# Will this change to a Trainium2 kernel pass its check?

The kernel runs 3 model parts in a row (qwen306, citri, f5) on the 8 cores of one Trainium2 chip. It is written with Tile and Bass and kept as a source tree under src/, which a build step joins into one file. The check builds it, runs it in the instruction-level simulator with the race detector on, and compares the outputs with a reference. The source before the change passes.

## The change

~~~diff
--- a/src/common/stream.py
+++ b/src/common/stream.py
@@ -1,10 +1,22 @@
 from src.common.arena import BF16, P, RING
 from src.common.order import Section
 SEMS = 12
+PIECE = 2048
+UNDERWAY = 3
 class Item:
     def __init__(self, name, cols, parts):
         self.name, self.cols, self.parts = name, cols, parts
         self.at = self.t = self.sem = self.mark = self.section = self.freed = None
+def pieces(item):
+    for view, src in item.parts:
+        out = view(item.t)
+        if len(out.shape) < 3:
+            yield out, src
+            continue
+        step = max(1, PIECE // (2 * out.shape[2]))
+        for k0 in range(0, out.shape[1], step):
+            k1 = min(k0 + step, out.shape[1])
+            yield out[:, k0:k1, :], src[:, k0:k1, :]
 class Stream:
     def __init__(self, kit):
         self.kit = kit
@@ -26,6 +38,7 @@
         with Section(self.kit, f"stream_{last}") as s:
             self.pump(s, last)
     def pump(self, s, last, engine=None):
+        underway = []
         while self.issued < len(self.order):
             item = self.order[self.issued]
             self.issued += 1
@@ -33,8 +46,11 @@
                 assert before.freed, f"{item.name} would overwrite {before.name}, still in use"
                 if before.freed[0] is s:
                     s.sp.need(before.freed[1])
-            for view, src in item.parts:
-                item.mark = s.dma(item.sem, view(item.t), src, engine)
+            for out, src in pieces(item):
+                if engine is None:
+                    s.sp.need(*underway[:-UNDERWAY + 1][-1:])
+                item.mark = s.dma(item.sem, out, src, engine)
+                underway.append(item.mark)
             item.section = s
             s.ends_at(item.mark, item.t)
             if item.name == last:
~~~

## Review

The diff cuts three-dimensional stream parts into pieces and makes the sp engine wait on an earlier piece's mark. This read of src/common/stream.py asks how pump, its semaphores and its marks stand before the change.

~~~text
$ cat -n src/common/stream.py | sed -n '1,70p'
1	from src.common.arena import BF16, P, RING
2	from src.common.order import Section
3	SEMS = 12
4	class Item:
5	    def __init__(self, name, cols, parts):
6	        self.name, self.cols, self.parts = name, cols, parts
7	        self.at = self.t = self.sem = self.mark = self.section = self.freed = None
8	class Stream:
9	    def __init__(self, kit):
10	        self.kit = kit
11	        self.sems = [kit.tc.alloc_semaphore(f"ring{i}") for i in range(SEMS)]
12	        self.items, self.order, self.issued, self.head = {}, [], 0, 0
13	    def plan(self, loads, elsewhere={}):
14	        for name, cols, parts in loads:
15	            self.items[name] = item = Item(name, cols, parts)
16	            item.at, item.sem = elsewhere.get(name), self.sems[len(self.order) % SEMS]
17	            if item.at is None:
18	                item.at = self.head if self.head + 2 * cols <= RING else 0
19	                self.head = item.at + (2 * cols + 31) // 32 * 32
20	            item.t = self.kit.arena.at(f"w_{name}", [P, cols], BF16, item.at)
21	            self.order.append(item)
22	    def overwritten(self, item):
23	        end = item.at + 2 * item.cols
24	        return [o for o in self.order[: self.order.index(item)] if o.at < end and item.at < o.at + 2 * o.cols]
25	    def fill(self, last):
26	        with Section(self.kit, f"stream_{last}") as s:
27	            self.pump(s, last)
28	    def pump(self, s, last, engine=None):
29	        while self.issued < len(self.order):
30	            item = self.order[self.issued]
31	            self.issued += 1
32	            for before in self.overwritten(item):
33	                assert before.freed, f"{item.name} would overwrite {before.name}, still in use"
34	                if before.freed[0] is s:
35	                    s.sp.need(before.freed[1])
36	            for view, src in item.parts:
37	                item.mark = s.dma(item.sem, view(item.t), src, engine)
38	            item.section = s
39	            s.ends_at(item.mark, item.t)
40	            if item.name == last:
41	                return item
42	    def use(self, s, name):
43	        item = self.items[name]
44	        assert item.section is not None, f"{name} is not loaded yet"
45	        return item, (item.mark if item.section is s else None)
46	    def free(self, s, name, mark):
47	        self.items[name].freed = (s, mark)
48	        s.ends_at(mark, self.items[name].t)
~~~

The file imports Section from src/common/order.py, and the diff calls need with a slice of marks that may be empty. This read asks what need, dma and ends_at do with a mark.

~~~text
$ cat -n src/common/order.py | sed -n '1,80p'
1	from typing import NamedTuple
2	class Mark(NamedTuple):
3	    lane: object
4	    n: int
5	class Lane:
6	    def __init__(self, engine, sem):
7	        self.engine, self.sem, self.n, self.seen = engine, sem, 0, {}
8	    def __call__(self, inst):
9	        inst.then_inc(self.sem, 1)
10	        self.n += 1
11	        return Mark(self, self.n)
12	    def need(self, *marks):
13	        for m in marks:
14	            if m is not None and self.seen.get(m.lane, 0) < m.n:
15	                self.engine.wait_ge(m.lane.sem, m.n)
16	                self.seen[m.lane] = m.n
17	class Section:
18	    def __init__(self, kit, name):
19	        self.kit, self.name, nc = kit, name, kit.nc
20	        self.pe = Lane(nc.tensor, kit.sems["pe"])
21	        self.act = Lane(nc.scalar, kit.sems["act"])
22	        self.dve = Lane(nc.vector, kit.sems["dve"])
23	        self.pool = Lane(nc.gpsimd, kit.sems["pool"])
24	        self.sp = Lane(nc.sync, kit.sems["sp"])
25	        self.dmas, self.ends, self.done = {}, {}, {}
26	    def __enter__(self):
27	        self.guard = self.kit.tc.tile_critical(name=self.name, done=self.done)
28	        self.guard.__enter__()
29	        return self
30	    def dma(self, sem, out, in_, engine=None):
31	        lane = self.dmas.setdefault(id(sem), Lane(None, sem))
32	        (engine or self.kit.nc.sync).dma_start(out=out, in_=in_).then_inc(sem, 16)
33	        lane.n += 16
34	        return Mark(lane, lane.n)
35	    def ends_at(self, mark, *tensors):
36	        for t in tensors:
37	            self.ends[id(t)] = (t, mark)
38	    def __exit__(self, *exc):
39	        if exc[0] is None:
40	            for t, mark in self.ends.values():
41	                self.done.setdefault((mark.lane.sem, mark.n), []).append(t[:])
42	            for lane in (self.pe, self.act, self.dve, self.pool, self.sp, *self.dmas.values()):
43	                if lane.n:
44	                    self.done.setdefault((lane.sem, lane.n), [])
45	        return self.guard.__exit__(*exc)
~~~

Need emits wait_ge with a mark's count, and dma adds 16 per piece on the item's semaphore; the pumped slice names the third-last piece. Hazards: an intermediate count that later pieces on one semaphore also reach (semaphore race); the sp engine blocked (deadlock); wrongly cut pieces (wrong values). Which lines pump, fill, plan and use the stream?

~~~text
$ grep -rnE '\.pump\(|\.fill\(|\.plan\(|Stream\(|\.dma\(|s\.sp\b|nc\.sync|stream\.use|overwritten' src
src/citri/mix.py:87:        items = [k.stream.use(s, f"cup{b}{g}") for g in range(3)]
src/citri/mix.py:142:        downs = [k.stream.use(s, f"cdown{b}{j}") for j in range(3)]
src/citri/output.py:24:            nc.sync.dma_start(out=out[first : first + 8 * n, :].rearrange("(r t) d -> t r d", t=n), in_=t["y1all"][slot : slot + n])
src/citri/gate.py:41:            s.sp.need(ahead.conv(0))
src/citri/gate.py:42:            k.stream.pump(s, fill)
src/citri/gate.py:47:        w, _ = k.stream.use(s, f"cse{b}")
src/schedule.py:28:    k.stream.plan([*qplan.loads(k.ins), *blocks[0], *mod])
src/schedule.py:29:    k.stream.plan(blocks[1], cplan.PLACES)
src/schedule.py:30:    k.stream.plan(rest, fplan.PLACES)
src/schedule.py:42:    k.stream.fill("up2")
src/schedule.py:53:        k.stream.fill("cse1")
src/qwen306/output.py:11:                nc.sync.dma_start(out=out[384:896, c0:c1].rearrange("(r t) d -> t r d", t=64), in_=y[0:64])
src/qwen306/output.py:14:                    nc.sync.dma_start(out=out[128 * tile : 128 * tile + 128, c0:c1].rearrange("(r t) d -> t r d", t=16), in_=y[64 + 16 * j : 80 + 16 * j])
src/qwen306/start.py:6:    load_x = lambda s, i: s.dma(k.loads[i], q[f"xin{i}"][:], x[128 * i : 128 * (i + 1), :])
src/qwen306/start.py:9:        ga = s.dma(k.loads[9], q["ga16"][:], ins["qwen306_g_a"].rearrange("(p k) -> p k", k=8), nc.scalar)
src/qwen306/start.py:11:        k.stream.pump(s, "wq")
src/qwen306/start.py:12:        k.stream.pump(s, "wv", nc.scalar)
src/qwen306/start.py:16:        load = lambda sem, out, src: s.dma(k.loads[sem], out, src.rearrange("(i p) f -> p i f", p=128))
src/qwen306/start.py:26:    k.stream.fill("wo3")
src/qwen306/mlp.py:21:            item, loaded = k.stream.use(s, f"{w}{j}")
src/qwen306/mlp.py:46:            s.sp.need(done[1])
src/qwen306/mlp.py:47:            k.stream.pump(s, fill)
src/qwen306/mlp.py:53:    item = [k.stream.use(s, f"down{j}") for j in range(GROUPS)]
src/qwen306/mlp.py:123:        s.sp.need(y[-1])
src/qwen306/attention.py:53:            s.sp.need(a.out[7])
src/qwen306/attention.py:54:            k.stream.pump(s, fill)
src/qwen306/late.py:21:        item, loaded = k.stream.use(s, f"{name}{g}")
src/qwen306/late.py:45:        items = [k.stream.use(s, f"down{j}")[0].t for j in range(HT // 4)]
src/qwen306/qkv.py:15:        self.w, self.scaled = {n: k.stream.use(s, f"w{n}")[0].t for n, _, _ in QKV}, {}
src/qwen306/oproj.py:11:    nc.sync.dma_start(out=xo[0:64, :], in_=x[bass.ds(pid * 64 + 384, 64), :])
src/qwen306/oproj.py:13:        nc.sync.dma_start(out=xo[64 + 16 * j : 80 + 16 * j, :], in_=x[bass.ds(pid * 16 + 128 * tile, 16), :])
src/qwen306/oproj.py:23:    need = [k.stream.use(s, f"wo{j}") for j in range(4)]
src/qwen306/oproj.py:43:    s.sp.need(heads)
src/common/kit.py:15:        self.stream = Stream(self)
src/common/stream.py:22:    def overwritten(self, item):
src/common/stream.py:27:            self.pump(s, last)
src/common/stream.py:32:            for before in self.overwritten(item):
src/common/stream.py:35:                    s.sp.need(before.freed[1])
src/common/stream.py:37:                item.mark = s.dma(item.sem, view(item.t), src, engine)
src/common/order.py:24:        self.sp = Lane(nc.sync, kit.sems["sp"])
(57 lines in all)
~~~

The grep named src/schedule.py as a caller of plan and fill. This read asks which items each plan holds, and in which order they are pumped.

~~~text
$ cat -n src/schedule.py | sed -n '1,70p'
1	from src.citri import output as citri_output
2	from src.citri import halo
3	from src.citri import plan as cplan
4	from src.citri.gate import gate
5	from src.citri.mix import block, sums
6	from src.common.arena import KEEP
7	from src.common.exchange import exchange
8	from src.common.kit import ACT, DVE, SP
9	from src.f5 import attention as f5_attention
10	from src.f5 import mlp as f5_mlp
11	from src.f5 import output as f5_output
12	from src.f5 import plan as fplan
13	from src.f5 import setup
14	from src.f5.config import PARTS
15	from src.qwen306 import late
16	from src.qwen306 import mlp as qmlp
17	from src.qwen306 import output as qwen_output
18	from src.qwen306 import plan as qplan
19	from src.qwen306.attention import Woven
20	from src.qwen306.oproj import own_x
21	from src.qwen306.start import start, vectors
22	def plans(k):
23	    plan = k.arena.plan
24	    k.q = plan(qplan.TABLE, "q") | plan(qplan.IN_RING, "q", 0)
25	    k.t = plan(cplan.TABLE, "c") | plan(cplan.IN_RING, "c", 0)
26	    k.f = plan(fplan.TABLE, "f") | plan(fplan.KEPT, "f", KEEP)
27	    blocks, (mod, rest) = cplan.loads(k.ins), fplan.loads(k.ins)
28	    k.stream.plan([*qplan.loads(k.ins), *blocks[0], *mod])
29	    k.stream.plan(blocks[1], cplan.PLACES)
30	    k.stream.plan(rest, fplan.PLACES)
31	    k.late = late.Late(k)
32	def run(k):
33	    plans(k)
34	    qwen(k)
35	    citri(k)
36	    f5(k)
37	def qwen(k):
38	    q = k.q
39	    start(k)
40	    k.rank(SP, ACT)
41	    own_x(k)
42	    k.stream.fill("up2")
43	    vectors(k)
44	    with exchange(k, q["mixRB"][:], q["mixRA"][:], sems=2) as x:
45	        Woven(k).run("cup01")
46	        for sem, half in enumerate("BA"):
47	            x.all_to_all([tuple(q[f"mix{side}{half}"][:].rearrange("p r h t -> p r (h t)") for side in "RS")], "R p S f -> S p R f", sem=sem)
48	    k.rank(DVE)
49	    qmlp.own_pass(k)
50	    with exchange(k, q["partR0"][:], q["partR1"][:], k.t["eA"][:], sems=3) as x:
51	        qmlp.partner_pass(k, x)
52	        qmlp.finish(k)
53	        k.stream.fill("cse1")
54	        halo.gather(k, x, 2)
55	def citri(k):
56	    t, f = k.t, k.f
57	    mod = (f["mod"][:].rearrange("p (r f) -> p r f", r=8), f["modS"][:], "R p f -> S p R f")
58	    with exchange(k, t["parts"][:], mod[0], sems=2) as x:
59	        block(k, 0)
60	        sums(k, x)
61	        x.all_gather(mod, sem=1)
62	    gate(k, 0, "fwo1")
63	    entry = [(f["hA"][:].rearrange("p r k t -> p r (k t)"), f["hS"][:].rearrange("p k t -> p (k t)"), "R p f -> S p R f"), (f["rsA"][:], f["rsS"][:], "R p f -> S p R f")]
64	    with exchange(k, t["parts"][:], *(out for out, _, _ in entry), sems=3) as x:
65	        block(k, 1)
66	        sums(k, x)
67	        gate(k, 1, None, lambda s: setup.prepare(k, s), lambda s, i, ready: setup.mean(k, s, i, ready))
68	        f5_attention.centre(k)
69	        x.gather_each(entry[0], sem=1)
70	        f5_attention.norm(k, lambda s: citri_output.own_rows(k, s), "fup3")
~~~

The grep named src/qwen306/start.py lines 11 and 12 as pumps on two engines. This read asks which sp waits or DMAs stand near them.

~~~text
$ cat -n src/qwen306/start.py | sed -n '1,45p'
1	from src.common.order import Section
2	from src.f5.setup import load as f5_load
3	def start(k):
4	    nc, ins, q, c = k.nc, k.ins, k.q, k.consts
5	    x = ins["qwen306_x"]
6	    load_x = lambda s, i: s.dma(k.loads[i], q[f"xin{i}"][:], x[128 * i : 128 * (i + 1), :])
7	    with Section(k, "qwen_start") as s:
8	        c.build(s)
9	        ga = s.dma(k.loads[9], q["ga16"][:], ins["qwen306_g_a"].rearrange("(p k) -> p k", k=8), nc.scalar)
10	        xin = [load_x(s, 0)]
11	        k.stream.pump(s, "wq")
12	        k.stream.pump(s, "wv", nc.scalar)
13	        c.load_rows(s, k.loads[8], {n: ins[f"qwen306_{n}"] for n in ("g_qn", "g_kn", "g_m")}, 0, nc.scalar)
14	        nc.scalar.preload_act_table_set("natural_log_exp_and_others")
15	        xin += [load_x(s, i) for i in range(1, 4)]
16	        load = lambda sem, out, src: s.dma(k.loads[sem], out, src.rearrange("(i p) f -> p i f", p=128))
17	        cs, sn = load(10, q["cos"][:], ins["qwen306_cos"]), load(11, q["sin"][:], ins["qwen306_sin"])
18	        xin += [load_x(s, i) for i in range(4, 8)]
19	        for i in range(8):
20	            s.ends_at(xin[i], q[f"xin{i}"])
21	        s.ends_at(cs, q["cos"])
22	        s.ends_at(sn, q["sin"])
23	        s.dve.need(ga)
24	        m = s.dve(nc.vector.tensor_copy(q["ga"][:], q["ga16"][:]))
25	        s.ends_at(m, q["ga"], q["ga16"])
26	    k.stream.fill("wo3")
27	def vectors(k):
28	    ins, c = k.ins, k.consts
29	    with Section(k, "vectors") as s:
30	        vec = lambda b, names: {f"{n}{b}": ins[f"citri_{n}{b}"] for n in names}
31	        c.load_rows(s, k.loads[0], {n: v for b in (0, 1) for n, v in vec(b, ("taps", "g_a", "b_a", "b_down", "b_ex", "ls")).items()}, 1)
32	        f5 = {f"f5_{n}": ins[f"f5_{n}"] for n in ("cond", "b_mod", "b_q", "b_k", "b_v", "b_o", "b_up", "b_down")}
33	        f5_load(k, s)
34	        c.load_rows(s, k.loads[1], {**vec(0, ("b_up", "b_sq")), **vec(1, ("b_up", "b_sq")), **f5}, 2)
~~~

Start.py line 11 pumps wq on the default engine and line 12 pumps wv on nc.scalar, and schedule.py line 28 shows that qplan.loads comes first. This read asks for the shape of each qwen load and so the pieces per item.

~~~text
$ cat -n src/qwen306/plan.py | sed -n '1,80p'
1	from src.common.arena import BF16, F32, P
2	from src.qwen306.config import EARLY, GROUPS, LATE, PIECES
3	QKV = (("q", 0, 256), ("k", 256, 128), ("v", 384, 128))
4	TABLE = {
5	    **{f"xin{i}": (2048 * i, [P, 1024], BF16) for i in range(8)},
6	    "xT": (66048, [P, 4, 8, 128], BF16),
7	    "ropeA": (20480, [P, 8, 2, 128], BF16),
8	    "ropeB": (24576, [P, 8, 2, 128], BF16),
9	    "cos": (32768, [P, 8, 64], BF16),
10	    "sin": (33792, [P, 8, 64], BF16),
11	    "gain": (35840, [P, 256], BF16),
12	    "ga16": (36352, [P, 8], BF16),
13	    "ga": (36384, [P, 8], F32),
14	    "qk": (36864, [P, 2, 384], BF16),
15	    "t1": (38400, [P, 2, 384], BF16),
16	    "t2": (39936, [P, 2, 384], BF16),
17	    "rop": (41472, [P, 2, 384], BF16),
18	    "junkx0": (43008, [P, 1024], BF16),
19	    "junkx1": (16384, [P, 1024], BF16),
20	    "junk": (28672, [P, 2, 384], BF16),
21	    "stat": (45056, [P, 128], F32),
22	    "qkT": (45568, [P, 3, 1024], BF16),
23	    "V": (30208, [P, 8, 130], BF16),
24	    "mix": (34816, [P, 2, 256], BF16),
25	    "peak": (36416, [P, 16], F32),
26	    "rinv": (36480, [P, 16], F32),
27	    **{f"prob{i}": (4096 * i, [P, 2, 1024], BF16) for i in range(2)},
28	    "probT": (8192, [P, 2, 2048], BF16),
29	    "wsq": (53760, [P, 2048], BF16),
30	    "wsk": (64000, [P, 1024], BF16),
31	    "wsv": (18432, [P, 1024], BF16),
32	    **{f"mix{side}{half}": (at, [P, 8, 2, 64], BF16)
33	       for side, half, at in (("S", "A", 53760), ("S", "B", 55808), ("R", "A", 57856), ("R", "B", 59904))},
34	    "xo": (61952, [P, 1024], BF16),
35	    "xoT": (64000, [P, 8, 128], BF16),
36	    "x2T": (0, [P, 8, 128], F32),
37	    "sqT": (16384, [P, 8, 128], BF16),
38	    "h2T": (18432, [P, 8, 128], BF16),
39	    "hidO": (20480, [P, 12, EARLY], BF16),
40	    "hidP": (4096, [P, 12, EARLY], BF16),
41	    "h2P": (8576, [P, 8, EARLY], BF16),
42	    "h2S": (14720, [P, 8, EARLY], BF16),
43	    **{f"part{side}{i}": (at + 1920 * i, [P, (6, 2)[i], EARLY], F32) for side, at in (("S", 10624), ("R", 70144)) for i in range(2)},
44	    "sil": (36864, [P, 2, 4 * EARLY], F32),
45	    "h2L": (22880, [P, 2, 8, LATE], BF16),
46	    "hidL": (24416, [P, 12, 2 * LATE], BF16),
47	    "silL0": (26720, [P, 8 * LATE], F32),
48	    "silL1": (28256, [P, 8 * LATE], F32),
49	    "xL": (6656, [P, 8, LATE], F32),
50	    "partSL": (49152, [P, 8, LATE], F32),
51	    "partRL": (50688, [P, 8, LATE], F32),
52	    "rb": (30720, [P, 128], F32),
53	    "y0T": (31232, [P, 8, 128], BF16),
54	}
55	IN_RING = {f"y0all{i}": (at, [P, 8, c1 - c0], BF16) for i, (at, (c0, c1)) in enumerate(zip((40960, 47104, 53248), PIECES))}
56	def loads(ins):
57	    def cut(k):
58	        return lambda t: t[:].rearrange("p (k n) -> p k n", k=k)
59	    def rows(w):
60	        return w.rearrange("(k p) n -> p k n", p=P)
61	    out = [(f"w{w}", 8 * n, [(cut(8), ins[f"qwen306_w_{w}"].rearrange("(p k) n -> p k n", k=8))]) for w, _, n in QKV]
62	    for j in range(4):
63	        out.append((f"wo{j}", 4096, [(cut(4), rows(ins["qwen306_w_o"][512 * j : 512 * (j + 1), :]))]))
64	    for j in range(GROUPS):
65	        for w in ("gate", "up"):
66	            out.append((f"{w}{j}", 4096, [(cut(8), rows(ins[f"qwen306_w_{w}"][:, 512 * j : 512 * (j + 1)]))]))
67	    for j in range(GROUPS):
68	        out.append((f"down{j}", 4096, [(cut(4), rows(ins["qwen306_w_down"][512 * j : 512 * (j + 1), :]))]))
69	    return out
~~~

Schedule.py line 3 imports src/citri/plan.py as cplan, and line 27 calls cplan.loads. This read asks for the whole list of citri loads.

~~~text
$ cat -n src/citri/plan.py | sed -n '1,70p'
1	from src.citri.config import EDGE
2	from src.common.arena import BF16, F32, P, WORK
3	TABLE = {
4	    "dg0": (53760, [P, 30, 128], BF16),
5	    "dg1": (61440, [P, 30, 128], BF16),
6	    "xc0": (4096, [P, 6, 96], BF16),
7	    **{f"y16{g}": (5248 + 576 * g, [P, 3, 96], BF16) for g in range(2)},
8	    "eS": (6400, [P, 2, EDGE], BF16),
9	    "eA": (49152, [P, 12, 2, EDGE], BF16),
10	    "pre0": (8576, [P, 4, 92], F32),
11	    "cen": (10784, [P, 6, 92], F32),
12	    "sq": (35328, [P, 6, 128], BF16),
13	    "pre1": (14112, [P, 4, 92], F32),
14	    "bias": (15616, [P, 12], F32),
15	    "mean": (15680, [P, 92], F32),
16	    "rstd": (10048, [P, 92], F32),
17	    "h": (70080, [P, 6, 94], BF16),
18	    "hid": (71264, [P, 12, 94], BF16),
19	    "yb": (16384, [P, 6, 92], F32),
20	    "x1": (18592, [P, 6, 92], F32),
21	    "lsb": (16064, [P, 2, 6], F32),
22	    "sums": (20800, [P, 12, 2], F32),
23	    "g1": (20896, [P, 6], F32),
24	    "g16": (20928, [P, 6], BF16),
25	    "cx0": (51648, [P, 3, 88], BF16),
26	    "cx1": (52192, [P, 3, 88], BF16),
27	    "cy0": (52736, [P, 3, 88], BF16),
28	    "cy1": (53280, [P, 3, 88], BF16),
29	    "part": (20992, [P, 6], F32),
30	    "parts": (21024, [P, 8, 6], F32),
31	    "pool": (21216, [P, 6], F32),
32	    "pool16": (21248, [P, 6], BF16),
33	    "z16": (21280, [P, 1], BF16),
34	    "gate": (21312, [P, 6], F32),
35	    "lsh": (21344, [P, 2, 6], F32),
36	    "rs": (21408, [P, 1], F32),
37	    "diag": (21440, [P, 92], F32),
38	    "y1T": (21824, [P, 6, 88], BF16),
39	}
40	IN_RING = {"y1all": (114688, [P, 8, 768], BF16)}
41	PLACES = {"cup10": WORK + 36864, "cup11": WORK + 43008, "cup12": 40960, "cdown10": 47104, "cse1": 53248, "cdown11": 114688, "cdown12": 120832}
42	def loads(ins):
43	    def cut(k):
44	        return lambda t: t[:, 0:3072].rearrange("p (k n) -> p k n", k=k)
45	    def rows(w):
46	        return w.rearrange("(k p) n -> p k n", p=P)
47	    def block(b):
48	        for j in range(3):
49	            yield f"cup{b}{j}", 3072, [(cut(6), rows(ins[f"citri_w_up{b}"][:, 512 * j : 512 * (j + 1)]))]
50	        for j in range(3):
51	            yield f"cdown{b}{j}", 3072, [(cut(4), rows(ins[f"citri_w_down{b}"][512 * j : 512 * (j + 1), :]))]
52	        yield f"cse{b}", 1344, [
53	            (lambda t: t[:, 0:576].rearrange("p (k n) -> p k n", k=6), rows(ins[f"citri_w_sq{b}"])),
54	            (lambda t: t[0:96, 576:1344], ins[f"citri_w_ex{b}"][:, :]),
55	        ]
56	    up0, up1, up2, down0, down1, down2, se = block(1)
57	    return list(block(0)), [up0, up1, up2, down0, se, down1, down2]
~~~

The order in which two DMAs of one queue add to one semaphore decides whether a wait for 16 of 48 pending is unambiguous. Which lines in docs describe DMA semaphore counts with several DMAs in flight?

~~~text
$ grep -rnE 'SemaphoreRace|[Ss]emaphore.*(DMAs|transfers).*(order|count|mix)|(DMAs|transfers).*[Ss]emaphore.*(order|count|mix)|wait.*(earlier|later) DMA|intermediate' docs
(library or docs, not printed)
~~~

The docs grep pointed to docs/trainium-docs/engines/05-dma-engines.md line 152 on two DMAs in flight on one semaphore. Does the surrounding text exempt DMAs of one queue?

~~~text
$ cat -n docs/trainium-docs/engines/05-dma-engines.md | sed -n '138,175p'
(library or docs, not printed)
~~~

Line 152 states that, with two DMAs in flight on one semaphore, a wait for the earlier one's count can pass before that DMA has fully landed, because early completions of the later one add to the count; it names no queue exemption in what was shown. Schedule.py line 12 imports src/f5/plan.py as fplan, and line 27 calls fplan.loads. This read asks whether each source has the same three dimensions as its view.

~~~text
$ cat -n src/f5/plan.py | sed -n '44,90p'
44	    "x2": (17408, [P, 8, 64], F32),
45	    "h2": (61440, [P, 8, 66], BF16),
46	    "bup": (60928, [P, 16], F32),
47	    "hid": (67840, [P, 16, 64], BF16),
48	    "y2T": (69888, [P, 8, 64], BF16),
49	    "x16": (71168, [P, 8, 64], BF16),
50	    **{f"y2all{i}": (36864 + 4096 * i, [64, 8, WIDE], BF16) for i in range(PARTS)},
51	}
52	PLACES = {
53	    "fqkv": 0, "fwo0": 57344, "fup0": 27264, "fwo1": 6144, "fup1": 14336,
54	    "fup2": 73728, "fup3": 81920, "fdown0": 65536, "fdown1": 90112, "fdown2": 98304, "fdown3": 106496,
55	}
56	def loads(ins):
57	    def cut(k, a=0, b=None):
58	        return lambda t: t[:].rearrange("p (k n) -> p k n", k=k)[:, :, a:b]
59	    def rows(w):
60	        return w.rearrange("(k p) n -> p k n", p=P)
61	    mod = [(f"fmod{j}", 3072, [(cut(4), rows(ins["f5_w_mod"][512 * j : 512 * (j + 1), :]))]) for j in range(2)]
62	    qkv = ("fqkv", 3072, [(cut(8, 128 * j, 128 * (j + 1)), rows(ins[f"f5_w_{n}"])) for j, n in enumerate("qkv")])
63	    wo = [(f"fwo{j}", 4096, [(cut(4), rows(ins["f5_w_o"][512 * j : 512 * (j + 1), :]))]) for j in range(2)]
64	    up = [(f"fup{j}", 4096, [(cut(8), rows(ins["f5_w_up"][:, 512 * j : 512 * (j + 1)]))]) for j in range(4)]
65	    down = [(f"fdown{j}", 4096, [(cut(4), rows(ins["f5_w_down"][512 * j : 512 * (j + 1), :]))]) for j in range(4)]
66	    return mod, [qkv, *wo, *up, *down]
~~~

Another hazard is that sp could block in a woven section and starve another wait. The grep named src/qwen306/mlp.py lines 46 and 47 as need then pump. Which engine produces the mark that sp needs?

~~~text
$ cat -n src/qwen306/mlp.py | sed -n '14,62p'
14	    nc, q, ar, n = k.nc, k.q, k.arena, EARLY
15	    wide = q["rb"][:, 0:n].unsqueeze(1).to_broadcast([128, 4, n])
16	    four = lambda ap: ap.rearrange("p (k n) -> p k n", k=4)
17	    read, prod, scaled = [], [], None
18	    for j in range(GROUPS):
19	        done = []
20	        for w, pair in (("gate", 0), ("up", 1)):
21	            item, loaded = k.stream.use(s, f"{w}{j}")
22	            s.pe.need(loaded, *([read[j - 2], prod[j - 2]] if j > 1 else []))
23	            bank = ar.bank(2 * pair + j % 2)
24	            for i in range(4):
25	                m = chain(s, cols(bank, i, n), [(cols(blocks(item.t, KT)[:, kk, :], i), h[:, kk, 0:n]) for kk in range(KT)], ready)
26	                if late and not (scaled or i):
27	                    scaled = late()
28	            done.append(s.pe(m))
29	            s.ends_at(done[-1], item.t)
30	        sil, gate, up = q["sil"][:, j % 2, :], ar.bank(j % 2)[:, 0 : 4 * n], ar.bank(2 + j % 2)[:, 0 : 4 * n]
31	        if late:
32	            s.dve.need(done[0], scaled)
33	            read.append(s.dve(nc.vector.tensor_tensor(out=four(sil), in0=four(gate), in1=wide, op=ALU.mult)))
34	            s.act.need(read[j])
35	            m = s.act(nc.scalar.activation(sil, sil, ACT.Silu))
36	            s.dve.need(m)
37	            m = s.dve(nc.vector.tensor_tensor(out=four(sil), in0=four(sil), in1=wide, op=ALU.mult))
38	        else:
39	            s.act.need(done[0], prod[j - 2] if j > 1 else None)
40	            m = s.act(nc.scalar.activation(sil, gate, ACT.Silu))
41	            read.append(m)
42	        s.dve.need(done[1], m)
43	        prod.append(s.dve(nc.vector.tensor_tensor(out=flat(hid[:, 4 * j : 4 * j + 4, :]), in0=up, in1=sil, op=ALU.mult)))
44	        diagonals(k, s, int(second), j)
45	        if fill and j == 1:
46	            s.sp.need(done[1])
47	            k.stream.pump(s, fill)
48	        next(extra, None)
49	    s.ends_at(read[-1], ar.psum[0])
50	    s.ends_at(prod[-1], q["sil"], ar.psum[1], *([q["rb"]] if late else []))
51	    return done[-1], prod
52	def down(k, s, hid, ready, groups, each):
53	    item = [k.stream.use(s, f"down{j}") for j in range(GROUPS)]
54	    def tile(bank, m8, c0, k0=0, k1=HT):
55	        pairs = [(cols(blocks(item[kk // 4][0].t, 4)[:, kk % 4, :], m8), hid[:, kk, :]) for kk in range(k0, k1)]
56	        return chain(s, cols(k.arena.bank(bank), m8 - c0, EARLY), pairs, [ready[kk // 4] for kk in range(k0, k1)], first=not k0, more=k1 < HT)
57	    early = HT - 4 if ready[-1] else 0
58	    if early:
59	        for bank, c0, _ in groups:
60	            tile(bank, c0, c0, 0, early)
61	    for g, (bank, c0, c1) in enumerate(groups):
62	        for m8 in range(c0, c1):
~~~

The f5 views of plan.py lines 57 to 66 keep three dimensions on both sides. Hazards weighed: semaphore count (open and firing), blocking, cut shapes, overwriting. Does the run report a wait that increments of two DMAs can meet?

## Verdict

1. The change cuts three-dimensional parts into pieces and, on the default engine, makes sp wait, before each piece from the fourth of a pump on, for the third-last piece issued (underway[:-2][-1:]). Each piece adds 16 to its item's semaphore (order.py lines 30 to 34).
2. Before, the parts of an item shared a semaphore too, but pump waited on no part: a reader in the section that loaded the item got item.mark, the last part's count (stream.py lines 37 and 45), which takes the increments of every part.
3. Semaphore count, fires: wo0 has 4096 columns cut by 4 (qwen306/plan.py line 63), so rows of 1024, step max(1, 2048 // (2 * 1024)) = 1, four pieces. start.py line 26 fills up to wo3 in a section of its own. Before piece 3, sp waits for 16 while pieces 1 and 2, also on wo0's semaphore, may be in flight: up to 48 increments can meet it. 05-dma-engines.md line 152 says that, with two DMAs in flight on one semaphore, a wait for the earlier one's count can pass before it has fully landed, because early completions of the later one add to the count. The detector's own rule was not read, so its report is likely rather than seen.
4. Blocking: the added waits name DMAs already issued on sp, and the needs that callers make before pump still stand ahead of them (citri/gate.py 41, qwen306/attention.py 53, qwen306/mlp.py 46). No cycle was found; not every waiter was read.
5. Shapes: the views and sources read have three matching dimensions; cse's second part is two-dimensional and passes whole.
6. Overwriting: where the earlier item was freed in the same section, need(before.freed[1]) still precedes all pieces of an item.

Forecast: semaphore race.

## The check

~~~text
tile_stack_qwen306_citri_f5.py: 34 modules, 2118 lines
E   concourse.bass_interp.WorkerRaceCondition: Worker process crashed during simulation: 1 (exit code 1), 2 (exit code 1), 3 (exit code 1), 4 (exit code 1), 5 (exit code 1), 6 (exit code 1), 7 (exit code 1), 8 (exit code 1)
E   Worker 1 raised bass_rust.SemaphoreRace: SP (I-375) waits for semaphore $121 ring3 >= 16, which can be met by SP (I-371) (incremented it to 16) and also by SP (I-373) (incremented it to 48): on hardware the wait may pass after either.
E   (The other workers' errors are in this exception's `raised`, and on stderr.)
1 failed
~~~

## Finding the cause

The run answered yes: SP waits for ring3 >= 16, met by I-371 (16) and I-373 (48). A cure would give each piece its own semaphore and each item a list of marks. Which lines of src/f5 read marks, semaphores or pump?

~~~text
$ grep -rnE 'pump\(|fill\(|stream\.|loaded|\.mark\b|\.sem\b|\.ends\b' src/f5
src/f5/mlp.py:23:    wo = [k.stream.use(s, f"fwo{j}") for j in range(2)]
src/f5/mlp.py:35:                k.stream.pump(s, "fdown3")
src/f5/mlp.py:43:        k.stream.free(s, f"fwo{j}", last)
src/f5/mlp.py:67:    items = [k.stream.use(s, f"fup{g}") for g in range(4)]
src/f5/mlp.py:107:        k.stream.free(s, f"fup{g}", done[g])
src/f5/mlp.py:114:    downs = [k.stream.use(s, f"fdown{j}") for j in range(4)]
src/f5/mlp.py:146:        k.stream.free(s, f"fdown{j}", last)
src/f5/setup.py:40:    w = [k.stream.use(s, f"fmod{j}") for j in range(2)]
src/f5/setup.py:41:    s.pe.need(*[loaded for _, loaded in w])
src/f5/setup.py:46:        k.stream.free(s, f"fmod{j}", last)
src/f5/setup.py:63:    item, loaded = k.stream.use(s, "fqkv")
src/f5/setup.py:66:    s.pe.need(loaded, sh)
src/f5/setup.py:77:    item = k.stream.use(s, "fqkv")[0]
src/f5/attention.py:33:                k.stream.pump(s, fill)
src/f5/attention.py:44:    item, loaded = k.stream.use(s, "fqkv")
src/f5/attention.py:45:    s.pe.need(loaded)
src/f5/attention.py:68:    k.stream.pump(s, "fdown1")
src/f5/attention.py:70:    k.stream.free(s, "fqkv", ready[2])
~~~

Beside src/f5, a list of marks would reach other readers of an item. Which lines of src name .mark, .sem, .ends, .sems, .freed or stream.free, stream.items or stream.use?

~~~text
$ grep -rnE '\.mark\b|\.sem\b|\.ends\b|\.sems\b|\.freed\b|stream\.(free|items|use)' src
src/citri/mix.py:87:        items = [k.stream.use(s, f"cup{b}{g}") for g in range(3)]
src/citri/mix.py:112:            k.stream.free(s, f"cup{b}{j}", up[j])
src/citri/mix.py:142:        downs = [k.stream.use(s, f"cdown{b}{j}") for j in range(3)]
src/citri/mix.py:187:            k.stream.free(s, f"cdown{b}{j}", y[-1])
src/citri/gate.py:47:        w, _ = k.stream.use(s, f"cse{b}")
src/citri/gate.py:77:        k.stream.free(s, f"cse{b}", last)
src/qwen306/mlp.py:21:            item, loaded = k.stream.use(s, f"{w}{j}")
src/qwen306/mlp.py:53:    item = [k.stream.use(s, f"down{j}") for j in range(GROUPS)]
src/qwen306/mlp.py:98:        s.ends_at(last, q["hidP"], *(k.stream.items[f"down{j}"].t for j in range(GROUPS)))
src/qwen306/mlp.py:126:        s.ends_at(last, q["hidO"], *(k.stream.items[f"down{j}"].t for j in range(GROUPS)))
src/qwen306/late.py:21:        item, loaded = k.stream.use(s, f"{name}{g}")
src/qwen306/late.py:25:        m = self.mark(s, (name, g), s.pe(m))
src/qwen306/late.py:26:        k.stream.free(s, f"{name}{g}", m)
src/qwen306/late.py:34:        m = self.mark(s, ("silu", g), s.dve(nc.vector.scalar_tensor_tensor(out=sil[:], in0=sil[:], scalar=1.0, in1=self.four(bank), op0=ALU.add, op1=ALU.mult)))
src/qwen306/late.py:45:        items = [k.stream.use(s, f"down{j}")[0].t for j in range(HT // 4)]
src/qwen306/late.py:49:        m = self.mark(s, ("down", half), s.pe(m))
src/qwen306/late.py:51:            k.stream.free(s, f"down{j}", m)
src/qwen306/qkv.py:15:        self.w, self.scaled = {n: k.stream.use(s, f"w{n}")[0].t for n, _, _ in QKV}, {}
src/qwen306/qkv.py:153:            self.k.stream.free(s, f"w{name}", self.pe_q[7])
src/qwen306/oproj.py:23:    need = [k.stream.use(s, f"wo{j}") for j in range(4)]
src/qwen306/oproj.py:45:        k.stream.free(s, f"wo{j}", heads)
src/common/kit.py:11:        self.sems = {n: tc.alloc_semaphore(f"lane_{n}") for n in LANES}
src/common/stream.py:9:        self.at = self.t = self.sem = self.mark = self.section = self.freed = None
src/common/stream.py:23:        self.sems = [kit.tc.alloc_semaphore(f"ring{i}") for i in range(SEMS)]
src/common/stream.py:28:            item.at, item.sem = elsewhere.get(name), self.sems[len(self.order) % SEMS]
src/common/stream.py:46:                assert before.freed, f"{item.name} would overwrite {before.name}, still in use"
src/common/stream.py:47:                if before.freed[0] is s:
src/common/stream.py:48:                    s.sp.need(before.freed[1])
src/common/stream.py:52:                item.mark = s.dma(item.sem, out, src, engine)
src/common/stream.py:53:                underway.append(item.mark)
src/common/stream.py:55:            s.ends_at(item.mark, item.t)
src/common/stream.py:61:        return item, (item.mark if item.section is s else None)
src/common/stream.py:63:        self.items[name].freed = (s, mark)
src/common/order.py:7:        self.engine, self.sem, self.n, self.seen = engine, sem, 0, {}
src/common/order.py:9:        inst.then_inc(self.sem, 1)
src/common/order.py:15:                self.engine.wait_ge(m.lane.sem, m.n)
src/common/order.py:20:        self.pe = Lane(nc.tensor, kit.sems["pe"])
src/common/order.py:21:        self.act = Lane(nc.scalar, kit.sems["act"])
src/common/order.py:22:        self.dve = Lane(nc.vector, kit.sems["dve"])
src/common/order.py:23:        self.pool = Lane(nc.gpsimd, kit.sems["pool"])
(67 lines in all)
~~~

A list of marks reaches need and ends_at as a list where a call hands the mark on untouched. Which lines of src compare, store or index a loaded mark?

~~~text
$ grep -rnE 'loaded|\bMark\b|isinstance|\.lane\b' src
src/qwen306/mlp.py:21:            item, loaded = k.stream.use(s, f"{w}{j}")
src/qwen306/mlp.py:22:            s.pe.need(loaded, *([read[j - 2], prod[j - 2]] if j > 1 else []))
src/qwen306/late.py:21:        item, loaded = k.stream.use(s, f"{name}{g}")
src/qwen306/late.py:22:        s.pe.need(loaded)
src/common/stream.py:60:        assert item.section is not None, f"{name} is not loaded yet"
src/common/order.py:2:class Mark(NamedTuple):
src/common/order.py:11:        return Mark(self, self.n)
src/common/order.py:14:            if m is not None and self.seen.get(m.lane, 0) < m.n:
src/common/order.py:15:                self.engine.wait_ge(m.lane.sem, m.n)
src/common/order.py:16:                self.seen[m.lane] = m.n
src/common/order.py:34:        return Mark(lane, lane.n)
src/common/order.py:41:                self.done.setdefault((mark.lane.sem, mark.n), []).append(t[:])
src/build.py:28:        if isinstance(n, (ast.FunctionDef, ast.AsyncFunctionDef, ast.ClassDef)):
src/build.py:30:        elif isinstance(n, (ast.Import, ast.ImportFrom)):
src/build.py:32:        elif isinstance(n, COMPS):
src/build.py:33:            todo += [x for x in ast.walk(n) if isinstance(x, ast.NamedExpr)]
src/build.py:34:        elif not isinstance(n, ast.Lambda):
src/build.py:35:            if isinstance(n, ast.Name) and not isinstance(n.ctx, ast.Load):
src/build.py:37:            if isinstance(n, (ast.ExceptHandler, ast.MatchAs, ast.MatchStar)) and n.name:
src/build.py:50:            ours = isinstance(n, ast.ImportFrom) and (n.level or (n.module or "").split(".")[0] == "src")
src/build.py:51:            ours = ours or isinstance(n, ast.Import) and any(a.name.split(".")[0] == "src" for a in n.names)
src/build.py:57:                    if isinstance(n, ast.Import):
src/build.py:65:            elif isinstance(n, ast.ImportFrom) and n.module == "__future__":
src/build.py:83:        """scopes: the local names of the enclosing functions; top: whether n runs when the module is loaded."""
src/build.py:86:        if isinstance(n, ast.Attribute) and isinstance(n.value, ast.Name) and n.value.id in self.modules and not local(n.value.id):
src/build.py:87:            assert isinstance(n.ctx, ast.Load) and n.lineno == n.end_lineno, f"{at}: not supported"
src/build.py:92:        if isinstance(n, ast.Name):
src/build.py:98:        if isinstance(n, (ast.Import, ast.ImportFrom)):
src/build.py:107:        if isinstance(n, ast.Global):
src/build.py:110:        if isinstance(n, (ast.FunctionDef, ast.AsyncFunctionDef, ast.ClassDef)) and not local(n.name) and n.name in self.own:
src/build.py:112:            self.edit(n.lineno, line.index(n.name.encode(), line.index(b"class " if isinstance(n, ast.ClassDef) else b"def ", n.col_offset) + 4), n.name, self.prefix + n.name)
src/build.py:113:        if isinstance(n, FUNCS):
src/build.py:120:            body = n.body if isinstance(n.body, list) else [n.body]
src/build.py:122:            mine -= {g for x in ast.walk(n) if isinstance(x, ast.Global) for g in x.names}
src/build.py:123:            inner = [s for s in scopes if not isinstance(s, frozenset)] + [mine]
src/build.py:126:        elif isinstance(n, ast.ClassDef):
src/build.py:131:        elif isinstance(n, COMPS):
src/build.py:133:            mine = {x.id for g in n.generators for x in ast.walk(g.target) if isinstance(x, ast.Name)}
src/build.py:134:            inner = [s for s in scopes if not isinstance(s, frozenset)] + [mine]
src/build.py:148:            end = old if isinstance(old, int) else col + len(old.encode())
(46 lines in all)
~~~

The cure is to stay at the twelve ring semaphores of stream.py line 3 before the change. Which lines of src rank or reorder SP, or allocate semaphores?

~~~text
$ grep -rnE 'alloc_semaphore|def rank|rank\(|manual_' src
src/citri/output.py:22:    with k.tc.If(k.rank(kit.SP) == 0):
src/citri/halo.py:30:        src = flat[:, bass.ds(k.rank(kit.DVE) * (2 * EDGE) + (EDGE * ab + 24), 2 * apart)]
src/citri/halo.py:40:        flag = t["eA"][:, bass.ds(k.rank(kit.DVE) + record, 1), ab, 48:49].to_broadcast([128, 3, 2])
src/main.py:11:    with ExitStack() as stack, tc.manual_schedule():
src/schedule.py:40:    k.rank(SP, ACT)
src/schedule.py:48:    k.rank(DVE)
src/qwen306/output.py:7:    with k.tc.If(k.rank(kit.SP) == 0):
src/qwen306/oproj.py:10:    pid = k.rank(kit.SP)
src/common/kit.py:11:        self.sems = {n: tc.alloc_semaphore(f"lane_{n}") for n in LANES}
src/common/kit.py:12:        self.loads = [tc.alloc_semaphore(f"load{i}") for i in range(12)]
src/common/kit.py:17:    def rank(self, *engines):
src/common/stream.py:23:        self.sems = [kit.tc.alloc_semaphore(f"ring{i}") for i in range(SEMS)]
src/f5/output.py:5:    with k.tc.If(k.rank(SP, ACT) == 0):
~~~

Main.py line 11 sets a manual schedule, and need and Section.__exit__ (order.py line 41) read the marks, while ends_at stores them; f5/attention.py pumps at lines 33 and 68. Which lines of src name item.sem, need[ or items[ with an index of one?

~~~text
$ grep -rnE 'item\.sem|items\[[a-z0-9]+\]|need\[|downs\[|wo\[|items\]|in items|in need|in downs|in wo\b|\.pump\(' src
src/citri/mix.py:89:            s.pe.need(items[g][1])
src/citri/mix.py:91:                pairs = [(cols(blocks(items[g][0].t, CT)[:, kk, :], i), t["h"][:, kk, 0 : n + 1]) for kk in range(k0, k1)]
src/citri/mix.py:143:        w = lambda kk, i: cols(blocks(downs[kk // 4][0].t, 4)[:, kk % 4, :], i)
src/citri/mix.py:150:            s.pe.need(gelu[g], downs[g][1])
src/citri/gate.py:42:            k.stream.pump(s, fill)
src/qwen306/start.py:11:        k.stream.pump(s, "wq")
src/qwen306/start.py:12:        k.stream.pump(s, "wv", nc.scalar)
src/qwen306/mlp.py:47:            k.stream.pump(s, fill)
src/qwen306/attention.py:54:            k.stream.pump(s, fill)
src/qwen306/oproj.py:30:                pairs = [(cols(blocks(need[kk // 4][0].t, 4)[:, kk % 4, :], m8), q[name][:, kk // 2, kk % 2, :]) for kk in range(OT)]
src/qwen306/oproj.py:31:                m = chain(s, cols(bank, m8 - lo, 64), pairs, [need[kk // 4][1] for kk in range(OT)])
src/common/stream.py:27:            self.items[name] = item = Item(name, cols, parts)
src/common/stream.py:28:            item.at, item.sem = elsewhere.get(name), self.sems[len(self.order) % SEMS]
src/common/stream.py:39:            self.pump(s, last)
src/common/stream.py:52:                item.mark = s.dma(item.sem, out, src, engine)
src/common/stream.py:59:        item = self.items[name]
src/common/stream.py:63:        self.items[name].freed = (s, mark)
src/common/stream.py:64:        s.ends_at(mark, self.items[name].t)
src/f5/mlp.py:27:    s.pe.need(*[x for _, x in wo])
src/f5/mlp.py:32:            m = chain(s, cols(bank, i % 2, 64), [(cols(blocks(wo[r // 4][0].t, 4)[:, r % 4, :], i), f["mA"][:, r, :]) for r in range(KT)])
src/f5/mlp.py:35:                k.stream.pump(s, "fdown3")
src/f5/mlp.py:69:        s.pe.need(items[g][1])
src/f5/mlp.py:71:            pairs = [(cols(blocks(items[g][0].t, KT)[:, kk, :], i), f["h2"][:, kk, 0:65]) for kk in range(k0, k1)]
src/f5/mlp.py:118:            s.pe.need(gelu[kk // 4], downs[kk // 4][1])
src/f5/mlp.py:119:        pairs = [(cols(blocks(downs[kk // 4][0].t, 4)[:, kk % 4, :], i), f["hid"][:, kk, :]) for kk in range(k0, k1)]
src/f5/attention.py:33:                k.stream.pump(s, fill)
src/f5/attention.py:68:    k.stream.pump(s, "fdown1")
~~~

The earlier grep showed src/f5/attention.py pumping twice, at lines 33 and 68, without naming the section. Do both pumps run in the code of one function?

~~~text
$ cat -n src/f5/attention.py | sed -n '18,76p'
18	        sq = s.act(nc.scalar.activation(f["sq"][:, 0:6, :], f["hS"][:], ACT.Square))
19	        rest = rstd_diagonal(k, s, [f["sq"][:, i % 6, :] for i in range(KT)], [sq] * KT, 64, 1.0, EPS, 7, f["rs"], f["dg"])
20	        next(rest)
21	        k.late.product(s, 2, 4)
22	        take = rows(s)
23	        wide, m = spread(k, s, f["dg"], 64, 7, next(rest))
24	        s.act.need(m)
25	        m = s.act(nc.scalar.copy(f["rsS"][:], wide))
26	        s.ends_at(m, f["rsS"], f["sq"], ar.psum[3], f["hS"])
27	        take()
28	        nc.scalar.preload_act_table(ACT.Exp)
29	        for half, bank in ((0, 5), (1, 3)):
30	            k.late.down(s, half, bank)
31	            if not half:
32	                s.sp.need(k.late.marks["down", 0][1])
33	                k.stream.pump(s, fill)
34	            k.late.take(s, half, bank)
35	        marks = [s.dve(nc.vector.tensor_scalar(out=f["xb"][:, i, :], in0=k.t["y1T"][:, source(i), 0:64], scalar1=f["mb"][:, i : i + 1], scalar2=None, op0=ALU.add)) for i in range(KT)]
36	        s.ends_at(marks[-1], f["xb"], f["mb"], k.t["y1T"])
37	        s.ends_at(s.dve(nc.vector.memset(f["V"][:], 1.0)), f["V"])
38	        scale_weights(k, s)
39	def qkv(k):
40	    with Section(k, "f5_qkv") as s:
41	        project_qkv(k, s)
42	def project_qkv(k, s):
43	    nc, f, c, ar = k.nc, k.f, k.consts, k.arena
44	    item, loaded = k.stream.use(s, "fqkv")
45	    s.pe.need(loaded)
46	    rstd = f["rsA"][:].rearrange("p r t -> p (r t)")
47	    biased, out = [], []
48	    def project(j):
49	        return chain(s, ar.bank(j), [(cols(blocks(item.t, KT)[:, kk, :], j), f["hA"][:, :, kk, :]) for kk in range(6)])
50	    def bias(j, m, scale):
51	        s.dve.need(m)
52	        n = s.dve(nc.vector.tensor_tensor(out=f["qn"][:, j, :], in0=ar.bank(j), in1=rstd, op=ALU.mult))
53	        s.act.need(n)
54	        biased.append(s.act(nc.scalar.activation(f["qb"][:, j, :], f["qn"][:, j, :], ACT.Identity, bias=f["bias"][:, j : j + 1], scale=scale)))
55	        return n
56	    def rope(j):
57	        s.pe.need(biased[j])
58	        m = s.pe(nc.tensor.matmul(ar.bank(3 + j), f["turn"][:], f["qb"][:, j, :], start=True, stop=True))
59	        warm(k, s, WARM["turn"], 5)
60	        s.dve.need(biased[j])
61	        a = s.dve(nc.vector.tensor_tensor(out=f["t1"][:, j, :], in0=f["qb"][:, j, :], in1=f["cosT"][:], op=ALU.mult))
62	        s.dve.need(m)
63	        b = s.dve(nc.vector.tensor_tensor(out=f["t2"][:, j, :], in0=ar.bank(3 + j), in1=f["sinT"][:], op=ALU.mult))
64	        s.dve.need(a, b)
65	        out.append(s.dve(nc.vector.tensor_tensor(out=f["qkT"][:, j, :], in0=f["t1"][:, j, :], in1=f["t2"][:, j, :], op=ALU.add)))
66	    ready = [s.pe(project(j)) for j in range(3)]
67	    s.sp.need(ready[0])
68	    k.stream.pump(s, "fdown1")
69	    warm(k, s, WARM["turn"], 5)
70	    k.stream.free(s, "fqkv", ready[2])
71	    s.ends_at(ready[2], f["hA"])
72	    bias(0, ready[0], 1.0)
73	    bias(1, ready[1], SCALE)
74	    rope(0)
75	    rope(1)
76	    read = bias(2, ready[2], 1.0)
~~~

The earlier grep showed src/f5/mlp.py line 35 pumping to fdown3 and line 23 using fwo. Which waits stand around that pump, and how are the loaded marks handed on?

~~~text
$ cat -n src/f5/mlp.py | sed -n '18,76p'
18	        s.ends_at(x16[-1], f["x16"])
19	def gate(f, chunk, i):
20	    return f["mod"][:, 8 * chunk + i : 8 * chunk + i + 1]
21	def project(k, s):
22	    nc, f, ar = k.nc, k.f, k.arena
23	    wo = [k.stream.use(s, f"fwo{j}") for j in range(2)]
24	    nc.scalar.preload_act_table(ACT.Gelu_apprx_tanh)
25	    s.dve(nc.vector.tensor_copy(f["h2"][:, :, 64:65], f["mod"][:, 8 * SHIFT_M : 8 * SHIFT_M + 8].unsqueeze(2)))
26	    warm(k, s, WARM["mix"], 5)
27	    s.pe.need(*[x for _, x in wo])
28	    x16 = []
29	    for g in range(4):
30	        bank, pair = ar.bank(g), range(2 * g, 2 * g + 2)
31	        for i in pair:
32	            m = chain(s, cols(bank, i % 2, 64), [(cols(blocks(wo[r // 4][0].t, 4)[:, r % 4, :], i), f["mA"][:, r, :]) for r in range(KT)])
33	            if i == 0:
34	                s.sp.need(s.pe(m))
35	                k.stream.pump(s, "fdown3")
36	        last = s.pe(m)
37	        s.dve.need(last)
38	        for i in pair:
39	            x2 = s.dve(nc.vector.scalar_tensor_tensor(out=f["x2"][:, i, :], in0=cols(bank, i % 2, 64), scalar=gate(f, GATE_A, i), in1=f["xb"][:, i, :], op0=ALU.mult, op1=ALU.add))
40	        s.act.need(x2)
41	        x16.append(s.act(nc.scalar.copy(f["x16"][:, pair[0] : pair[1] + 1, :], f["x2"][:, pair[0] : pair[1] + 1, :])))
42	    for j in range(2):
43	        k.stream.free(s, f"fwo{j}", last)
44	    s.ends_at(last, f["mA"])
45	    return x16
46	def centre(k, s, x16):
47	    nc, f = k.nc, k.f
48	    acc = k.arena.bank(0)[:, 0:64]
49	    mean = mean_over_width(k, s, acc, [f["x16"][:, i, :] for i in range(KT)], x16)
50	    warm(k, s, WARM["square"], 5)
51	    s.dve.need(mean)
52	    wide = lambda ap: ap.unsqueeze(2).to_broadcast([128, 4, 64])
53	    h, sq = [], []
54	    for a in HALVES:
55	        m = s.dve(nc.vector.scalar_tensor_tensor(out=f["cen"][:, a, :], in0=acc.unsqueeze(1).to_broadcast([128, 4, 64]), scalar=-1.0, in1=f["x2"][:, a, :], op0=ALU.mult, op1=ALU.add))
56	        s.act.need(m)
57	        sq.append(s.act(nc.scalar.activation(f["sq"][:, a, :], f["cen"][:, a, :], ACT.Square)))
58	        s.dve.need(m)
59	        h.append(s.dve(nc.vector.tensor_tensor(out=f["h2"][:, a, 0:64], in0=f["cen"][:, a, :], in1=wide(f["mod1"][:, 8:16][:, a]), op=ALU.mult)))
60	    xb = s.dve(nc.vector.tensor_tensor(out=f["xb"][:], in0=f["x2"][:], in1=f["mb"][:, 8:16].unsqueeze(2).to_broadcast([128, KT, 64]), op=ALU.add))
61	    s.ends_at(h[1], f["mod1"])
62	    s.ends_at(sq[1], f["cen"])
63	    s.ends_at(xb, f["x2"], f["mb"])
64	    return h, sq, xb
65	def up(k, s, h, sq):
66	    nc, f, c, ar = k.nc, k.f, k.consts, k.arena
67	    items = [k.stream.use(s, f"fup{g}") for g in range(4)]
68	    def tiles(g, some, k0=0, k1=KT):
69	        s.pe.need(items[g][1])
70	        for i in some:
71	            pairs = [(cols(blocks(items[g][0].t, KT)[:, kk, :], i), f["h2"][:, kk, 0:65]) for kk in range(k0, k1)]
72	            m = chain(s, cols(ar.bank(4 + g), i, 65), pairs, [h[kk // 4] for kk in range(k0, k1)], first=not k0, more=k1 < KT)
73	        return m
74	    def bias(g):
75	        s.dve.need(done[g])
76	        added, four = ar.bank(4 + g)[:, 0:260].rearrange("p (k n) -> p k n", k=4)[:, :, 64], slice(4 * g, 4 * g + 4)
~~~

F5/attention.py shows each pump in the code of a different function; oproj.py line 31 hands marks to chain as a list. Which lines of src define chain and pass its marks to need?

~~~text
$ grep -rnE 'def chain|\.need\((ready|need|marks|m\b|\*)|\bready\[|need\(r' src/common
src/common/mm.py:1:def chain(s, acc, pairs, ready=None, first=True, more=False):
src/common/mm.py:4:            s.pe.need(ready[i])
src/common/norm.py:6:        s.pe.need(ready[i * len(ready) // len(tiles)] if ready else None)
src/common/norm.py:13:        s.pe.need(ready[i])
src/common/norm.py:17:    s.dve.need(m)
src/common/norm.py:20:    s.pool.need(m)
src/common/norm.py:24:    s.dve.need(m)
src/common/norm.py:30:    s.pe.need(ready)
src/common/stream.py:51:                    s.sp.need(*underway[:-UNDERWAY + 1][-1:])
src/common/consts.py:29:        s.dve.need(m)
src/common/consts.py:47:        s.pe.need(*ready)
src/common/attend.py:13:        self.s.pe.need(*ready)
src/common/attend.py:23:            s.pe.need(*(self.back[o][b // 4] for o in (t - 1, t - 2) if o in self.back and len(self.back[o]) > b // 4))
src/common/attend.py:46:                s.pe.need(*self.free(kt))
src/common/softmax.py:6:    s.act.need(m, p_free)
src/common/softmax.py:10:    s.dve.need(*ready)
src/common/softmax.py:12:    s.dve.need(m)
~~~

The grep showed chain handing each mark on to s.pe.need at mm.py line 4, so a list of marks reaches need unchanged. The patch gives each piece the next of the twelve ring semaphores and each item a list of marks. Does the check pass with it?

The message names SP waiting for ring3 >= 16, which I-371 meets (to 16) and I-373 can meet (to 48). Ring3 is the semaphore of wo0, the fourth item in the order (plan, stream.py line 28; qwen306/plan.py lines 61 to 63). Its four pieces each add 16 to that one semaphore (stream.py line 52). Before piece 3, the added line 51 waits for the mark of piece 0, which is 16, while pieces 1 and 2 may still be in flight on ring3; their increments can fill the count. The added wait set it off: earlier code waited for an item's total alone. The cure puts successive pieces on successive ring semaphores and makes an item's mark a list, so that within one throttled pump no two unfinished pieces share one.

~~~diff
--- a/src/common/order.py
+++ b/src/common/order.py
@@ -11,7 +11,9 @@
         return Mark(self, self.n)
     def need(self, *marks):
         for m in marks:
-            if m is not None and self.seen.get(m.lane, 0) < m.n:
+            if isinstance(m, list):
+                self.need(*m)
+            elif m is not None and self.seen.get(m.lane, 0) < m.n:
                 self.engine.wait_ge(m.lane.sem, m.n)
                 self.seen[m.lane] = m.n
 class Section:
@@ -38,7 +40,8 @@
     def __exit__(self, *exc):
         if exc[0] is None:
             for t, mark in self.ends.values():
-                self.done.setdefault((mark.lane.sem, mark.n), []).append(t[:])
+                for m in mark if isinstance(mark, list) else [mark]:
+                    self.done.setdefault((m.lane.sem, m.n), []).append(t[:])
             for lane in (self.pe, self.act, self.dve, self.pool, self.sp, *self.dmas.values()):
                 if lane.n:
                     self.done.setdefault((lane.sem, lane.n), [])
--- a/src/common/stream.py
+++ b/src/common/stream.py
@@ -6,7 +6,7 @@
 class Item:
     def __init__(self, name, cols, parts):
         self.name, self.cols, self.parts = name, cols, parts
-        self.at = self.t = self.sem = self.mark = self.section = self.freed = None
+        self.at = self.t = self.mark = self.section = self.freed = None
 def pieces(item):
     for view, src in item.parts:
         out = view(item.t)
@@ -22,10 +22,11 @@
         self.kit = kit
         self.sems = [kit.tc.alloc_semaphore(f"ring{i}") for i in range(SEMS)]
         self.items, self.order, self.issued, self.head = {}, [], 0, 0
+        self.sent, self.underway = 0, {}
     def plan(self, loads, elsewhere={}):
         for name, cols, parts in loads:
             self.items[name] = item = Item(name, cols, parts)
-            item.at, item.sem = elsewhere.get(name), self.sems[len(self.order) % SEMS]
+            item.at = elsewhere.get(name)
             if item.at is None:
                 item.at = self.head if self.head + 2 * cols <= RING else 0
                 self.head = item.at + (2 * cols + 31) // 32 * 32
@@ -38,7 +39,7 @@
         with Section(self.kit, f"stream_{last}") as s:
             self.pump(s, last)
     def pump(self, s, last, engine=None):
-        underway = []
+        underway = self.underway.setdefault(s, [])
         while self.issued < len(self.order):
             item = self.order[self.issued]
             self.issued += 1
@@ -46,11 +47,13 @@
                 assert before.freed, f"{item.name} would overwrite {before.name}, still in use"
                 if before.freed[0] is s:
                     s.sp.need(before.freed[1])
+            item.mark = []
             for out, src in pieces(item):
                 if engine is None:
                     s.sp.need(*underway[:-UNDERWAY + 1][-1:])
-                item.mark = s.dma(item.sem, out, src, engine)
-                underway.append(item.mark)
+                item.mark.append(s.dma(self.sems[self.sent % SEMS], out, src, engine))
+                self.sent += 1
+                underway.append(item.mark[-1])
             item.section = s
             s.ends_at(item.mark, item.t)
             if item.name == last:
~~~

The kernel likely passes: within one throttled pump, each added wait of SP then names a semaphore on which one DMA is in flight, and readers in the section that loaded the item wait for every piece of it. The open risk is Tile's treatment of a tile listed under several values.

~~~text
tile_stack_qwen306_citri_f5.py: 34 modules, 2124 lines
Relative error of output 0 in the simulator: 3.097e-03
Relative error of output 1 in the simulator: 3.607e-03
Relative error of output 2 in the simulator: 4.466e-03
1 passed
~~~

The fix was run again with one part left out at a time (lines of the changed kernel):
- src/common/order.py:14: needed; without it: E   AttributeError: 'list' object has no attribute 'lane'
- src/common/order.py:41: needed; without it: E   AttributeError: 'list' object has no attribute 'lane'
- src/common/stream.py:9: not needed, the check passes without it.
- src/common/stream.py:25: needed; without it: E   AttributeError: 'common_stream__Stream' object has no attribute 'underway'
- src/common/stream.py:28: not needed, the check passes without it.
- src/common/stream.py:41: not needed, the check passes without it.
- src/common/stream.py:49: needed; without it: E   AttributeError: 'NoneType' object has no attribute 'append'
- src/common/stream.py:52: needed; without it: E   concourse.bass_interp.WorkerRaceCondition: Worker process crashed during simulation: 1 (exit code 1), 2 (exit code 1), 3 (exit code 1), 4 (exit code 1), 5 (exit code 1), 6 (exit code 1), 7 (exit c

What is left of the fix, which passes:

~~~diff
--- a/src/common/order.py
+++ b/src/common/order.py
@@ -11,7 +11,9 @@
         return Mark(self, self.n)
     def need(self, *marks):
         for m in marks:
-            if m is not None and self.seen.get(m.lane, 0) < m.n:
+            if isinstance(m, list):
+                self.need(*m)
+            elif m is not None and self.seen.get(m.lane, 0) < m.n:
                 self.engine.wait_ge(m.lane.sem, m.n)
                 self.seen[m.lane] = m.n
 class Section:
@@ -38,7 +40,8 @@
     def __exit__(self, *exc):
         if exc[0] is None:
             for t, mark in self.ends.values():
-                self.done.setdefault((mark.lane.sem, mark.n), []).append(t[:])
+                for m in mark if isinstance(mark, list) else [mark]:
+                    self.done.setdefault((m.lane.sem, m.n), []).append(t[:])
             for lane in (self.pe, self.act, self.dve, self.pool, self.sp, *self.dmas.values()):
                 if lane.n:
                     self.done.setdefault((lane.sem, lane.n), [])
--- a/src/common/stream.py
+++ b/src/common/stream.py
@@ -22,6 +22,7 @@
         self.kit = kit
         self.sems = [kit.tc.alloc_semaphore(f"ring{i}") for i in range(SEMS)]
         self.items, self.order, self.issued, self.head = {}, [], 0, 0
+        self.sent, self.underway = 0, {}
     def plan(self, loads, elsewhere={}):
         for name, cols, parts in loads:
             self.items[name] = item = Item(name, cols, parts)
@@ -46,11 +47,13 @@
                 assert before.freed, f"{item.name} would overwrite {before.name}, still in use"
                 if before.freed[0] is s:
                     s.sp.need(before.freed[1])
+            item.mark = []
             for out, src in pieces(item):
                 if engine is None:
                     s.sp.need(*underway[:-UNDERWAY + 1][-1:])
-                item.mark = s.dma(item.sem, out, src, engine)
-                underway.append(item.mark)
+                item.mark.append(s.dma(self.sems[self.sent % SEMS], out, src, engine))
+                self.sent += 1
+                underway.append(item.mark[-1])
             item.section = s
             s.ends_at(item.mark, item.t)
             if item.name == last:
~~~

## Why

The changed pump in src/common/stream.py put all pieces of an item on one ring semaphore, 16 each, and on the default engine made SP wait for the third-last piece's count while two later pieces could be in flight. The run raised SemaphoreRace: SP's wait (I-375) for ring3 >= 16 can be met by I-371, at 16, and by I-373, at 48. The message names no item; by plan order it is likely wo0. With successive pieces on successive ring semaphores and lists of marks, the check passed; without the stream.py:52 part a WorkerRaceCondition came back, its detail cut off.

To carry away: a wait for an early piece's count failed where later pieces, issued before that wait, added to the same semaphore; a pump that waited on no part, as before, and successive pieces on successive semaphores, as in the patch, held.

Read before the verdict: src/common/stream.py:1-70, src/common/order.py:1-80, src/schedule.py:1-70, src/qwen306/start.py:1-45, src/qwen306/plan.py:1-80, src/citri/plan.py:1-70, docs/trainium-docs/engines/05-dma-engines.md:138-175, src/f5/plan.py:44-90, src/qwen306/mlp.py:14-62.
